# Will this change to a Trainium2 kernel pass its check?

The kernel runs 3 model parts in a row (gemma1b, dsv2, olmo1) on the 8 cores of one Trainium2 chip. It is written with Tile and Bass and kept as a source tree under src/, which a build step joins into one file. The check builds it, runs it in the instruction-level simulator with the race detector on, and compares the outputs with a reference. The source before the change passes.

## The change

~~~diff
--- a/src/common/softmax.py
+++ b/src/common/softmax.py
@@ -1,22 +1,24 @@
 from src.common.kit import ACT, ALU, F32
 from src.common.ops import activate, rowmax, ts
-def row_softmax(k, name, parts, ready, scale):
-    n, stats, last = parts[0][0].shape[0], [], None
-    top, total = k.sb.tiny(f"{name}_top", [n, len(parts)], F32), k.sb.tiny(f"{name}_sum", [n, len(parts)], F32)
-    k.dve.wait(ready)
-    for i, (s, _, _) in enumerate(parts):
-        last = rowmax(k, top[:, i : i + 1], s)
-    k.dve.wait(last)
-    a = ts(k.dve, top[:], top[:], -scale, ALU.mult)
-    k.act.wait(a)
-    for i, (s, e, _) in enumerate(parts):
-        read = activate(k, e, s, ACT.Exp, scale=scale, bias=top[:, i : i + 1], accum=total[:, i : i + 1])
-        stats.append(read)
+def row_softmax(k, name, parts, scale):
+    top, total = k.sb.tiny(f"{name}_top", [128, len(parts)], F32), k.sb.tiny(f"{name}_sum", [128, len(parts)], F32)
+    column = lambda t, i, s: t[0 : s.shape[0], i : i + 1]
+    maxima = []
+    for i, (s, ready, _, _) in enumerate(parts):
+        k.dve.wait(ready)
+        maxima.append(rowmax(k, column(top, i, s), s))
+    for i, (s, _, _, _) in enumerate(parts):
+        k.dve.wait(maxima[i])
+        maxima[i] = ts(k.dve, column(top, i, s), column(top, i, s), -scale, ALU.mult)
+    reads = []
+    for i, (s, _, e, _) in enumerate(parts):
+        k.act.wait(maxima[i])
+        reads.append(activate(k, e, s, ACT.Exp, scale=scale, bias=column(top, i, s), accum=column(total, i, s)))
     done = []
-    for i, (_, e, p) in enumerate(parts):
-        k.dve.wait(stats[i])
-        a = k.dve.done(k.nc.vector.reciprocal(total[:, i : i + 1], total[:, i : i + 1]))
+    for i, (s, _, e, p) in enumerate(parts):
+        k.dve.wait(reads[i])
+        a = k.dve.done(k.nc.vector.reciprocal(column(total, i, s), column(total, i, s)))
         k.dve.wait(a)
-        done.append(ts(k.dve, p, e, total[:, i : i + 1], ALU.mult))
-    return done, read
+        done.append(ts(k.dve, p, e, column(total, i, s), ALU.mult))
+    return done, reads
 
--- a/src/dsv2/attend.py
+++ b/src/dsv2/attend.py
@@ -8,8 +8,12 @@
     mm(k, s, sb["qn"][:, h, q], sb["kn"][:, h, 0:keys], True, False)
     mm(k, s, sb["q_rot"][rot, q], sb["k_rot"][rot, 0:keys], False, False)
     t = mm(k, s[:, keys - 128 : keys], k.c["ident"], k.c["tri"], False, True, mark=True)
+    k.m["d_scores", g, h] = (s, t, sb[f"d_prob{g}"][:, h, :], sb[f"d_probn{g}"][:, h, :])
+def softmax(k, g, banks):
     k.act.wait(k.m["y", 2].read if g else None)
-    k.m["d_prob", g, h], k.banks.free[bank] = row_softmax(k, f"d{g}{h}", [(s, sb[f"d_prob{g}"][:, h, :], sb[f"d_probn{g}"][:, h, :])], t, SCALE)
+    done, reads = row_softmax(k, f"d{g}", [k.m["d_scores", g, 0], k.m["d_scores", g, 1]], SCALE)
+    for h in (0, 1):
+        k.m["d_prob", g, h], k.banks.free[banks[h]] = done[h], reads[h]
 def turn_probs(k, g, h, bank):
     sb = k.sb
     k.pe.wait(k.m["d_prob", g, h], k.banks.free[bank])
--- a/src/dsv2/config.py
+++ b/src/dsv2/config.py
@@ -3,6 +3,7 @@
 SCALE = 0.093819419
 HIDDEN = [(128 * j, min(128, FF - 128 * j)) for j in range(6)]
 PAD = 128 * 6 - FF
+LAST = 64
 GROUPS = ((0, 48), (48, 80), (128, 128))
 def half(g):
     return divmod(GROUPS[g][0], 128)
--- a/src/dsv2/inputs.py
+++ b/src/dsv2/inputs.py
@@ -2,7 +2,7 @@
 from src.common.consts import Batch
 from src.common.kit import BF
 from src.common.stream import tiles
-from src.dsv2.config import FF, HIDDEN, PAD
+from src.dsv2.config import FF, HIDDEN, LAST, PAD
 def load_small(k):
     batch = Batch(k, k.pool, "dsv2_small")
     for name in ("cos", "sin"):
@@ -24,7 +24,9 @@
         k.m["d_pad"] = k.pool.done(k.nc.gpsimd.memset(k.sb[name][:, 16 * FF : 16 * FF + PAD], 0.0))
 def load_down(k, after):
     down, n = k.ins["dsv2_w_down"], HIDDEN[-1][1]
+    k.pool.wait(after, k.pool.last)
+    zeros = k.pool.done(k.nc.gpsimd.memset(k.sb["d_down"][32:LAST, 5, :], 0.0))
     for j in range(5):
         k.m.setdefault("d_down", []).append(k.stream.load(k.sb["d_down"][:, j : j + 1, :], tiles(down, j, j + 1), after))
-    k.m["d_down"].append(k.stream.load(k.sb["d_down"][0:n, 5, :], down[640:684, :], after))
+    k.m["d_down"].append(k.stream.load(k.sb["d_down"][0:n, 5, :], down[640:684, :], zeros))
 
--- a/src/dsv2/mlp.py
+++ b/src/dsv2/mlp.py
@@ -1,6 +1,6 @@
 from src.common.kit import ACT, ALU
 from src.common.ops import act_copy, activate, copy, mm, tt
-from src.dsv2.config import FF, GROUPS, HIDDEN, half
+from src.dsv2.config import FF, GROUPS, HIDDEN, LAST, half
 def _product(k, g, j, w, bank):
     (_, n), (h, c0), h0 = GROUPS[g], half(g), HIDDEN[j][0]
     k.pe.wait(k.m["d_pad"], k.m[w], k.m["xg", h], k.banks.free[bank])
@@ -8,11 +8,15 @@
         t = mm(k, k.banks.acc(bank, 128, n), k.sb[w][:, FF * kt + h0 : FF * kt + h0 + 128], k.sb[f"xg{h}"][:, kt // 2, 128 * (kt % 2) + c0 : 128 * (kt % 2) + c0 + n],
                kt == 0, kt == 15, mark=kt == 15)
     return t
+def zero_rows(k):
+    for g in range(3):
+        k.pool.wait(k.pool.last)
+        k.m["d_zeros"] = k.pool.done(k.nc.gpsimd.memset(k.sb[f"d_hid{g}"][32:LAST, 5, :], 0.0))
 def up_tile(k, g, j, banks):
     sb, (c0, n), size = k.sb, GROUPS[g], HIDDEN[j][1]
     for w, bank, out in (("d_gate", banks[0], sb["d_a"]), ("d_up", banks[1], sb[f"d_hid{g}"])):
         t = _product(k, g, j, w, bank)
-        k.dve.wait(t, k.m["r2", half(g)[0]], k.m.get("d_a free"))
+        k.dve.wait(t, k.m["r2", half(g)[0]], k.m.get("d_a free"), k.m["d_zeros"])
         k.m["d_ab", g] = k.banks.free[bank] = tt(k.dve, out[0:size, j, 0:n], k.banks.acc(bank, size, n), sb["r2"][0:size, c0 : c0 + n], ALU.mult)
 def act(k, g):
     sb, n, size = k.sb, GROUPS[g][1], HIDDEN[-1][1]
@@ -30,8 +34,9 @@
     k.pe.wait(k.m["d_down"], k.m["d_hid", g], k.banks.free[bank])
     for s in range(4):
         m = 2 * (4 * quad + s) + i
-        for j, (_, size) in enumerate(HIDDEN):
-            t = mm(k, y[:, s, :], sb["d_down"][0:size, j, 128 * m : 128 * m + 128], sb[f"d_hid{g}"][0:size, j, :], j == 0, j == 5, mark=j == 5)
+        for j in range(6):
+            rows = slice(0, LAST if j == 5 else 128)
+            t = mm(k, y[:, s, :], sb["d_down"][rows, j, 128 * m : 128 * m + 128], sb[f"d_hid{g}"][rows, j, :], j == 0, j == 5, mark=j == 5)
     lane = k.act if on_act else k.dve
     lane.wait(t)
     out = src[:, 4 * quad : 4 * quad + 4, i, :]
--- a/src/gemma1b/attend.py
+++ b/src/gemma1b/attend.py
@@ -9,7 +9,11 @@
     mm(k, s, k.c["ident"][0:n, 0:n], sb["mask"][0:n, a, :], True, False)
     for half in (0, 1):
         t = mm(k, s, sb["qT"][:, half, 128 * a : 128 * a + n], sb["kT"][:, half, :], False, half == 1, mark=half == 1)
-    k.m["prob", a], k.banks.free[bank] = row_softmax(k, f"g{a}", [(s, sb["prob"][0:n, a, :], sb["probn"][0:n, a, :])], t, SCALE)
+    k.m["scores", a] = (s, t, sb["prob"][0:n, a, :], sb["probn"][0:n, a, :])
+def softmax(k, banks):
+    (k.m["prob", 0], k.m["prob", 1]), reads = row_softmax(k, "g", [k.m["scores", 0], k.m["scores", 1]], SCALE)
+    for bank, read in zip(banks, reads):
+        k.banks.free[bank] = read
 def turn_probs(k, a, bank):
     sb, n = k.sb, ROWS[a]
     k.pe.wait(k.m["prob", a], k.banks.free[bank])
--- a/src/schedule.py
+++ b/src/schedule.py
@@ -60,12 +60,13 @@
     qkv.turn_rotated(k, "k", 2, 0)
     qkv.rotate(k, "q", 1, 0)
     qkv.turn_rotated(k, "q", 0, 1)
-    attend.scores(k, 0, 2)
     qkv.values(k, 1)
     qkv.project(k, "v", 2)
     inputs.load_up(k, "w_up", 6, 9, k.pe.last)
+    attend.scores(k, 0, 2)
     qkv.turn_rotated(k, "q", 1, 0)
     attend.scores(k, 1, 3)
+    attend.softmax(k, (2, 3))
     qkv.values(k, 2)
     turn_x.own_x(k, 6)
     inputs.load_down(k, 0, 2, k.pe.last)
@@ -75,6 +76,7 @@
 def gemma1b_out(k):
     consts.turn_gains(k, 6)
     fold.turn_tables(k, 7)
+    warm(k, 8, 5)
     d_inputs.load_kv(k, [k.m["mix"], k.m["kr", "q", 1], k.m["xo"]])
     d_inputs.load_tiles(k, "w_q", 0, 4)
     out.w_o(k, 0)
@@ -89,8 +91,8 @@
     d_inputs.load_tiles(k, "w_lift", 0, 4)
     d_inputs.load_tiles(k, "w_o", 0, 16)
     d_inputs.pad(k, done)
-    for name in ("gate", "up"):
-        for k0 in (0, 4, 8, 12):
+    for name, tiles in (("gate", (0, 4, 8, 12)), ("up", (0, 4))):
+        for k0 in tiles:
             d_inputs.load_up(k, name, k0, k0 + 4, done)
 UP = ((0, 2), (1, 3))
 def gemma1b_down(k, g, banks=(0, 1, 2)):
@@ -126,7 +128,6 @@
     act_tables.use(k, "gelu")
     mlp.late_act(k, 2)
     act_tables.use(k, "exp")
-    gemma1b_down(k, 2)
 def queries(k, g, banks):
     for part, bank in zip((2, 0, 1), banks):
         project.query_tile(k, g, part, bank)
@@ -140,18 +141,29 @@
     lift.values(k, g, d)
     lift.scale_keys(k, g, 0, a)
     lift.scale_keys(k, g, 1, b)
+def turn_keys(k, banks, *halves):
+    for n in halves:
+        o_keys.turn_half(k, n // 2, n % 2, banks[n % 2], n % 2 == 1)
+        if n % 2 and n // 2 < 4:
+            o_inputs.load_keys(k, n // 2 + 2, k.m["keys read", n // 2])
 def dsv2_attention(k):
     project.latents(k, 0, 4)
     project.rotate_keys(k, 0, 3)
     queries(k, 0, (5, 6, 7))
-    finish.rows(k, 0, (0, 1))
+    gemma1b_down(k, 2)
+    finish.rows(k, 0, (3, 4))
     project.latents(k, 1, 4)
     project.rotate_keys(k, 1, 3)
     queries(k, 1, (5, 6, 7))
     finish.rows(k, 1, (0, 1))
+    for k0 in (8, 12):
+        d_inputs.load_up(k, "up", k0, k0 + 4, k.m["kvT", 1])
+    d_inputs.load_down(k, k.m["folded"])
+    k.m["kT free"] = k.m["up done", 2]
     lift_half(k, 0, (4, 5, 2, 3))
     d_attend.scores(k, 0, 0, 6)
     d_attend.scores(k, 0, 1, 7)
+    d_attend.softmax(k, 0, (6, 7))
     lift_half(k, 1, (4, 5, 0, 1))
     d_attend.turn_probs(k, 0, 0, 2)
     d_attend.turn_probs(k, 0, 1, 3)
@@ -159,6 +171,7 @@
     d_attend.mix(k, 0, 1, 7)
     d_attend.scores(k, 1, 0, 4)
     d_attend.scores(k, 1, 1, 5)
+    d_attend.softmax(k, 1, (4, 5))
     finish.start(k, 2, 0)
     finish.end(k, 2, 1)
     d_attend.turn_probs(k, 1, 0, 2)
@@ -166,26 +179,27 @@
     d_attend.mix(k, 1, 0, 6)
     d_attend.mix(k, 1, 1, 7)
     finish.rows(k, 2, (0, 1))
+    for c in (0, 1):
+        o_inputs.load_keys(k, c, [k.m["query", 1, 1], k.m["down", 2]])
+    warm(k, 6, 2)
     d_out.w_o(k, 0, 4)
     d_out.residual(k, 0, 4)
+    turn_keys(k, (6, 7), 0)
     d_out.send(k, 0, 0)
     d_out.w_o(k, 1, 5)
     d_out.residual(k, 1, 5)
+    turn_keys(k, (6, 7), 1)
     d_out.send(k, 1, 1)
+    turn_keys(k, (6, 7), 2, 3)
     o_project.prepare(k)
+    d_mlp.zero_rows(k)
 def stream_for_olmo1(k):
-    d_inputs.load_down(k, [k.m["folded"], k.m["kvT", 1]])
-    k.m["kT free"] = k.m["up done", 2]
-    for c in (0, 1):
-        o_inputs.load_keys(k, c, [k.m["xg", 0], k.m["down", 2]])
     for i in range(3):
         for k0 in (0, 8):
-            o_inputs.load_projection(k, i, k0, k0 + 8, ())
-def turn_keys(k, banks, *halves):
-    for n in halves:
-        o_keys.turn_half(k, n // 2, n % 2, banks[n % 2], n % 2 == 1)
-        if n % 2 and n // 2 < 4:
-            o_inputs.load_keys(k, n // 2 + 2, k.m["keys read", n // 2])
+            o_inputs.load_projection(k, i, k0, k0 + 8, k.m["xg", 0] if i + k0 == 0 else ())
+    free = [k.m["d_out", 1], k.m["xg", 1]]
+    for part in (2, 3, 4):
+        o_inputs.load_values(k, part, free)
 def dsv2_mlp_and_olmo1(k):
     up = lambda g, j: d_mlp.up_tile(k, g, j, UP[j % 2])
     def down(g, *quads, banks=(0, 1, 2, 3)):
@@ -198,14 +212,14 @@
     d_mlp.act(k, 0)
     up(1, 0)
     down(0, 0, 1, 2, 3, banks=(4, 5, 6, 7))
-    turn_keys(k, (4, 5), 0, 1)
+    turn_keys(k, (4, 5), 4, 5)
     up(1, 1)
-    turn_keys(k, (4, 5), 2, 3)
+    turn_keys(k, (4, 5), 6, 7)
     up(1, 2)
     d_mlp.finish(k, 0, 6)
     o_project.send(k)
     up(1, 3)
-    turn_keys(k, (4, 5), 4, 5)
+    turn_keys(k, (4, 5), 8, 9)
     up(1, 4)
     up(1, 5)
     d_mlp.act(k, 1)
@@ -218,14 +232,14 @@
         o_project.project(k, i, 5)
     o_project.token_scales(k, 4)
     down(1, 2, 3)
-    turn_keys(k, (6, 7), 6, 7)
+    turn_keys(k, (6, 7), 10)
     o_project.rotate(k, 4, 5)
-    turn_keys(k, (6, 7), 8, 9)
+    turn_keys(k, (6, 7), 11)
     up(2, 1)
-    turn_keys(k, (6, 7), 10, 11)
-    for part in (2, 3, 4, 5, 0, 1):
-        o_inputs.load_values(k, part, [k.m["d_out", 1], k.m["xg", 1], k.m["keys read", 5] if part == 0 else None])
-    o_inputs.load_wo(k, ())
+    for part in (0, 1):
+        o_inputs.load_values(k, part, k.m["keys read", 5])
+    o_inputs.load_wo(k, k.m["y1b", 0])
+    o_inputs.load_values(k, 5, k.m["d_y", 1].read)
     o_attend.scores(k, 0, 96, 4)
     up(2, 2)
     o_attend.turn_scores(k, 4, 5, 6)
~~~

## Review

The diff reorders many calls in src/schedule.py: loads of w_up, d_down, keys and values move, and softmax now takes both score banks together. This look at lines 50 to 129 of src/schedule.py asks which calls stand before the moved ones and which banks they use.

~~~text
$ cat -n src/schedule.py | sed -n '50,129p'
50	    qkv.turn_rotated(k, "k", 0, 0)
51	    tables.build(k, "q", 1)
52	    qkv.project(k, "v", 0)
53	    qkv.rotate(k, "k", 2, 0)
54	    qkv.turn_rotated(k, "k", 1, 1)
55	    qkv.rotate(k, "q", 0, 1)
56	    qkv.values(k, 0)
57	    qkv.project(k, "v", 1)
58	    inputs.load_up(k, "w_up", 0, 3, k.pe.last)
59	    inputs.load_up(k, "w_up", 3, 6)
60	    qkv.turn_rotated(k, "k", 2, 0)
61	    qkv.rotate(k, "q", 1, 0)
62	    qkv.turn_rotated(k, "q", 0, 1)
63	    attend.scores(k, 0, 2)
64	    qkv.values(k, 1)
65	    qkv.project(k, "v", 2)
66	    inputs.load_up(k, "w_up", 6, 9, k.pe.last)
67	    qkv.turn_rotated(k, "q", 1, 0)
68	    attend.scores(k, 1, 3)
69	    qkv.values(k, 2)
70	    turn_x.own_x(k, 6)
71	    inputs.load_down(k, 0, 2, k.pe.last)
72	    attend.turn_probs(k, 0, 4)
73	    attend.turn_probs(k, 1, 5)
74	    attend.mix(k, 7)
75	def gemma1b_out(k):
76	    consts.turn_gains(k, 6)
77	    fold.turn_tables(k, 7)
78	    d_inputs.load_kv(k, [k.m["mix"], k.m["kr", "q", 1], k.m["xo"]])
79	    d_inputs.load_tiles(k, "w_q", 0, 4)
80	    out.w_o(k, 0)
81	    for g in range(3):
82	        out.residual(k, g, (1, 6, 7)[g], 0)
83	    act_tables.use(k, "gelu")
84	def stream_for_dsv2(k):
85	    done = [k.m["x1", 2], k.m["y_attn"]]
86	    d_inputs.load_tiles(k, "w_q", 4, 10, k.m["hT", 0])
87	    inputs.load_down(k, 2, 7)
88	    d_inputs.load_tiles(k, "w_q", 10, 16)
89	    d_inputs.load_tiles(k, "w_lift", 0, 4)
90	    d_inputs.load_tiles(k, "w_o", 0, 16)
91	    d_inputs.pad(k, done)
92	    for name in ("gate", "up"):
93	        for k0 in (0, 4, 8, 12):
94	            d_inputs.load_up(k, name, k0, k0 + 4, done)
95	UP = ((0, 2), (1, 3))
96	def gemma1b_down(k, g, banks=(0, 1, 2)):
97	    for c in range(3):
98	        mlp.down_part(k, g, c, banks[c], c == 1)
99	def gemma1b_mlp(k):
100	    up = lambda g, j: mlp.up_tile(k, g, j, UP[j % 2])
101	    late = lambda j: mlp.late_tile(k, 2, j, UP[j % 2])
102	    for j in range(7):
103	        up(0, j)
104	        for i in {1: (0, 1), 2: (2, 3), 3: (4, 5), 4: (6, 7), 5: (8,)}.get(j, ()):
105	            fold.fold_tile(k, "wkv", i)
106	    for j in range(7):
107	        up(1, j)
108	        if j > 1:
109	            fold.fold_tile(k, "wq", 2 * j - 4), fold.fold_tile(k, "wq", min(2 * j - 3, 8))
110	    gemma1b_down(k, 0, (4, 5, 6))
111	    act_tables.use(k, "exp")
112	    gemma1b_down(k, 1, (7, 4, 5))
113	    fold.fold_lift(k)
114	    late(0), late(1)
115	    finish.start(k, 0, 7)
116	    late(2)
117	    finish.end(k, 0, 4)
118	    late(3)
119	    finish.send(k, 0, 5)
120	    late(4)
121	    finish.start(k, 1, 6)
122	    late(5)
123	    finish.end(k, 1, 7)
124	    late(6)
125	    finish.send(k, 1, 4)
126	    act_tables.use(k, "gelu")
127	    mlp.late_act(k, 2)
128	    act_tables.use(k, "exp")
129	    gemma1b_down(k, 2)
~~~

The lines showed banks 2 and 3 for scores, and gate and up loads of four tile groups behind d_inputs.pad. The diff defers two up loads and adds a memset of d_down, memsets of the d_hid tiles and waits with lists. This look at src/dsv2/inputs.py, named in the diff, asks which tiles these loads write and what they wait for.

~~~text
$ cat -n src/dsv2/inputs.py | sed -n '1,30p'
1	import concourse.bass as bass
2	from src.common.consts import Batch
3	from src.common.kit import BF
4	from src.common.stream import tiles
5	from src.dsv2.config import FF, HIDDEN, PAD
6	def load_small(k):
7	    batch = Batch(k, k.pool, "dsv2_small")
8	    for name in ("cos", "sin"):
9	        batch.load(k.sb.tiny(f"d_{name}", [128, 2, 32], BF)[:], k.ins[f"dsv2_{name}"].rearrange("(i p) c -> p i c", p=128))
10	    k.m["dsv2_small"] = batch.mark()
11	def load_kv(k, after=()):
12	    kv, raw = tiles(k.ins["dsv2_w_kv"], 0, 16), k.sb["d_wkv_raw"]
13	    k.m["d_wkv_raw"] = [k.stream.load(raw[:, :, 0:128], kv[:, :, bass.ds((k.sp_pid // 2) * 128, 128)], after),
14	                        k.stream.load(raw[:, :, 128:192], kv[:, :, 512:576])]
15	def load_tiles(k, name, k0, k1, after=()):
16	    out = {"w_q": "d_wq_raw", "w_lift": "d_lift", "w_o": "d_wo"}[name]
17	    k.m.setdefault(("loaded", out), []).append(k.stream.load(k.sb[out][:, k0:k1, :], tiles(k.ins[f"dsv2_{name}"], k0, k1), after))
18	def load_up(k, name, k0, k1, after):
19	    out = k.sb[f"d_{name}"][:, FF * k0 : FF * k1].rearrange("p (k c) -> p k c", c=FF)
20	    k.m.setdefault(f"d_{name}", []).append(k.stream.load(out, tiles(k.ins[f"dsv2_w_{name}"], k0, k1), after))
21	def pad(k, after):
22	    k.pool.wait(after)
23	    for name in ("d_gate", "d_up"):
24	        k.m["d_pad"] = k.pool.done(k.nc.gpsimd.memset(k.sb[name][:, 16 * FF : 16 * FF + PAD], 0.0))
25	def load_down(k, after):
26	    down, n = k.ins["dsv2_w_down"], HIDDEN[-1][1]
27	    for j in range(5):
28	        k.m.setdefault("d_down", []).append(k.stream.load(k.sb["d_down"][:, j : j + 1, :], tiles(down, j, j + 1), after))
29	    k.m["d_down"].append(k.stream.load(k.sb["d_down"][0:n, 5, :], down[640:684, :], after))
~~~

Answered: load_up writes slices of d_gate and d_up, pad zeroes their tails, and load_down writes d_down rows 0 to 43 of slot 5. Placement is not shown there. This grep over src asks where d_down, d_hid, d_up, kT and the tiles around them are placed and which file holds the memory plan.

~~~text
$ grep -rnE '"?(d_down|d_up|d_hid|kT)\b|d_hid\{|sb\.(place|at|put|alloc)|def (tiny|place|load|wait|done)' src
src/olmo1/inputs.py:3:def load_keys(k, chunk, after):
src/olmo1/inputs.py:6:def load_projection(k, i, k0, k1, after):
src/olmo1/inputs.py:9:def load_values(k, part, after):
src/olmo1/inputs.py:13:def load_wo(k, after):
src/olmo1/plan.py:2:def place(k):
src/olmo1/plan.py:4:    row("B", 0, ("o_kT", [128, 96, 128], BF), ("o_w", [128, 16, 768], BF))
src/olmo1/attend.py:5:    k.pe.wait(k.m["o_q"], k.m["o_kT"], k.banks.free[bank] if first == 0 else None)
src/olmo1/attend.py:7:        k.m["o_S"] = mm(k, k.banks.acc(bank, 128, 1, pair), k.sb["o_kT"][:, pair, :], k.sb["o_q"][:, pair : pair + 1], True, True, mark=pair == last - 1)
src/olmo1/keys.py:10:    out, src = sb["o_kT"][:, pair : pair + 8, :].rearrange("p a s -> p (a s)"), k.banks.turn(bank, 128, 1024)
src/olmo1/keys.py:12:    lane.wait(t, k.m["kT free"])
src/olmo1/keys.py:14:    k.m.setdefault("o_kT", []).append(e)
src/gemma1b/inputs.py:12:def load_x(k):
src/gemma1b/inputs.py:15:def load_qkv(k, name):
src/gemma1b/inputs.py:17:def load_tables(k):
src/gemma1b/inputs.py:19:def load_out(k):
src/gemma1b/inputs.py:23:def load_up(k, name, k0, k1, after=()):
src/gemma1b/inputs.py:26:def load_down(k, k0, k1, after=()):
src/gemma1b/inputs.py:35:def load_small(k):
src/gemma1b/plan.py:4:def place(k):
src/gemma1b/plan.py:12:             ("kT", [128, 2, 384], BF), ("qT", [128, 2, 192], BF), ("v", [128, 3, 256], BF), ("t1", [128, 2, 256], F32),
src/gemma1b/attend.py:7:    k.pe.wait(k.m["kT"], k.m["qT"][a], k.m["own"], k.banks.free[bank])
src/gemma1b/attend.py:11:        t = mm(k, s, sb["qT"][:, half, 128 * a : 128 * a + n], sb["kT"][:, half, :], False, half == 1, mark=half == 1)
src/schedule.py:26:        inputs.load_up(k, "w_gate", k0, k0 + 3)
src/schedule.py:58:    inputs.load_up(k, "w_up", 0, 3, k.pe.last)
src/schedule.py:59:    inputs.load_up(k, "w_up", 3, 6)
src/schedule.py:66:    inputs.load_up(k, "w_up", 6, 9, k.pe.last)
src/schedule.py:71:    inputs.load_down(k, 0, 2, k.pe.last)
src/schedule.py:87:    inputs.load_down(k, 2, 7)
src/schedule.py:94:            d_inputs.load_up(k, name, k0, k0 + 4, done)
src/schedule.py:177:    d_inputs.load_down(k, [k.m["folded"], k.m["kvT", 1]])
src/schedule.py:178:    k.m["kT free"] = k.m["up done", 2]
src/common/finished.py:13:    def done(self):
src/common/arena.py:20:    def tiny(self, name, shape, dtype):
src/common/stream.py:8:    def load(self, out, in_, after=()):
src/common/lanes.py:9:    def done(self, inst):
src/common/lanes.py:14:    def wait(self, *marks):
src/common/consts.py:27:    def load(self, out, in_):
src/common/consts.py:32:def load_first(k):
src/common/consts.py:49:def load_second(k):
src/dsv2/inputs.py:6:def load_small(k):
(59 lines in all)
~~~

The grep showed that plan.py files with row calls place memory, o_kT with o_w in row B at 0, and that keys.py line 12 waits for kT free, set at src/schedule.py line 178. The grep was cut before src/dsv2/plan files. This one over src asks for every row offset and tile shape.

~~~text
$ grep -rnE '(row\(|\(".*\[[0-9a-zA-Z, *+]+\], (BF|F32|FP8|F8)\)|d_hid|def row)' src
src/olmo1/project.py:6:    temp = sb.tiny("o_rot_t", [128, 128], F32)
src/olmo1/project.py:10:    k.m["o_rot"] = stt(dve, sb.tiny("o_rot", [128, 128], BF)[:], k.c["swap128"], k.g["sin"], temp[:], ALU.mult, ALU.add)
src/olmo1/project.py:11:    k.m["ones_f"] = k.pool.done(k.nc.gpsimd.memset(sb.tiny("ones_f", [128, 1], F32)[:], 1.0))
src/olmo1/project.py:30:    scale = sb.tiny("o_scale", [128, 48], F32)
src/olmo1/plan.py:4:    row("B", 0, ("o_kT", [128, 96, 128], BF), ("o_w", [128, 16, 768], BF))
src/olmo1/plan.py:5:    row("B", 24576 + 8192, ("y2_all", [48, 8, 256], BF))
src/olmo1/plan.py:6:    row("C", 0, ("o_keys", [128, 2, 16, 128], BF))
src/olmo1/plan.py:7:    at = row("C", 0, ("o_v0", [128, 64, 128], BF), ("y1T", [128, 8, 2, 48], BF), ("o_c", [128, 16, 48], BF), ("o_sq", [128, 16, 48], BF),
src/olmo1/plan.py:8:             ("o_mix", [128, 8, 2, 48], BF))
src/olmo1/plan.py:10:    row("D", 36864, ("o_v1", [128, 16, 128], BF))
src/olmo1/plan.py:11:    at = row("D", 46272, ("o_v2", [128, 16, 128], BF), ("o_wo", [128, 16, 256], BF))
src/olmo1/plan.py:13:    at = row("D", 40960, ("o_e", [96, 128], F32), ("o_p", [96, 128], BF), ("o_pT", [128, 96], BF), ("o_qk", [128, 4, 48], BF),
src/olmo1/plan.py:14:             ("o_vT", [128, 96], F32), ("o_q", [128, 96], BF), ("o_qxk", [128, 96], F32))
src/olmo1/plan.py:16:    row("D", 25600, ("o_cg", [128, 16, 48], BF))
src/olmo1/plan.py:17:    row("D", 31232, ("o_s", [128, 96], F32))
src/olmo1/out.py:9:    y2 = sb.tiny("y2b", [128, 2, 48], BF)
src/olmo1/out.py:12:def rows(k, bank):
src/olmo1/out.py:13:    tok = k.sb.tiny("y2_tok", [48, 256], BF)
src/main.py:30:    nc.sync.dma_start(out=outs[1][0:128, :], in_=row("y1_all0"))
src/main.py:31:    nc.sync.dma_start(out=outs[2][:, :], in_=row("y2_all"))
src/main.py:32:    nc.sync.dma_start(out=outs[1][128:256, :], in_=row("y1_all1"))
src/gemma1b/turn_x.py:21:        sb.tiny("x_ssq", [128, 3], F32)
src/gemma1b/plan.py:6:    row("A", 0, ("x_tok", [128, 3, 1152], BF), ("xT", [128, 9, 384], BF), ("w_k", [128, 9, 256], BF), ("w_v", [128, 9, 256], BF),
src/gemma1b/plan.py:7:        ("w_q", [128, 9, 256], BF), ("w_o", [128, 8, 1152], BF))
src/gemma1b/plan.py:8:    row("B", 0, ("w_gate", [128, KT * FF + PAD], BF), ("w_up", [128, KT * FF + PAD], BF), ("w_down", [128, 7, 1152], BF))
src/gemma1b/plan.py:9:    row("C", 22656, ("junk", [128, 3, 1152], BF), ("x48", [48, 1152], BF))
src/gemma1b/plan.py:10:    at = row("D", 0, ("mask", [128, 2, 384], BF), ("cos", [128, 3, 128], BF), ("sin", [128, 3, 128], BF), ("head_gains", [1, 512], BF),
src/gemma1b/plan.py:11:             ("ck", [128, 3, 256], F32), ("sk", [128, 3, 256], F32), ("cq", [128, 2, 256], F32), ("sq", [128, 2, 256], F32),
src/gemma1b/plan.py:12:             ("kT", [128, 2, 384], BF), ("qT", [128, 2, 192], BF), ("v", [128, 3, 256], BF), ("t1", [128, 2, 256], F32),
src/gemma1b/plan.py:13:             ("t2", [128, 2, 256], F32), ("kr", [128, 2, 256], BF), ("prob", [128, 2, 384], F32), ("probn", [128, 2, 384], BF),
src/gemma1b/plan.py:14:             ("probT", [128, 3, 192], BF))
src/gemma1b/plan.py:15:    at = row("D", at, ("mix_src", [128, 8, 2, 24], BF), ("mix", [128, 8, 2, 24], BF), ("cos_q", [128, 2, 128], BF), ("sin_q", [128, 2, 128], BF))
src/gemma1b/plan.py:17:    at = row("D", 32768, ("xo", [128, KT, OWN], BF), ("x1", [128, KT, OWN], F32))
src/gemma1b/plan.py:19:        at = row("D", at, (f"nsq{slot}", [128, KT, EACH], BF), (f"yg{slot}", [128, KT, EACH], F32), (f"x1g{slot}", [128, KT, EACH], F32))
src/gemma1b/plan.py:21:        at = row("D", at, (f"h_src{g}", [128, KT, EACH], BF), (f"yr_src{g}", [128, KT + 2, EACH], BF))
src/gemma1b/plan.py:22:    at = row("D", at, ("y0_tok", [16, 1152], BF))
src/gemma1b/plan.py:25:        row("D", BLOCK * g, (f"hT{g}", [128, 8, KT, EACH], BF), (f"hid{g}", [128, 7, 128], BF), (f"y_src{g}", [128, 8, KT, EACH], BF),
src/gemma1b/plan.py:27:    row("D", BLOCK * 2 + 2304 + 1792, ("gate2", [128, 7, 128], BF))
src/gemma1b/plan.py:28:    row("D", BLOCK * GROUPS, ("act1", [128, 2, 128], BF))
src/gemma1b/finish.py:27:def rows(k, g, banks):
(78 lines in all)
~~~

The listing gave o_kT at B 0, o_w after it, w_gate, w_up and w_down in the same row, o_keys at C 0, and o_v0, o_v1, o_v2, o_wo at C 0 and D offsets, but no dsv2 rows because it was cut. This grep over src/dsv2/plan.py asks for all lines of that plan.

~~~text
$ grep -rnE . src/dsv2/plan.py
1:from src.common.kit import BF, F32
2:from src.dsv2.config import FF, GROUPS, PAD
3:def place(k):
4:    row = k.sb.row
5:    row("C", 0, ("d_wq", [128, 9, 384], BF), ("d_wkv", [128, 9, 192], BF), ("d_lift", [128, 4, 512], BF), ("d_wo", [128, 16, 256], BF),
6:        ("d_down", [128, 6, 2048], BF))
7:    row("C", 27264, ("d_wq_raw", [128, 16, 384], BF), ("d_wkv_raw", [128, 16, 192], BF))
8:    row("A", 0, ("d_gate", [128, 16 * FF + PAD], BF), ("d_up", [128, 16 * FF + PAD], BF))
9:    at = row("D", 43712, *((f"yr{h}", [128, 8, 11, 16], BF) for h in (0, 1)),
10:             *((f"kvT{h}", [128, 512], BF) for h in (0, 1)), *((f"kv_src{h}", [128, 64], BF) for h in (0, 1)),
11:             *((f"k_raw{h}", [128, 128], BF) for h in (0, 1)))
12:    at = row("D", at, ("qn", [128, 2, 256], BF), ("q_raw", [128, 256], BF), ("q_rot", [128, 256], BF), ("d_t1", [128, 128], F32),
13:        ("d_t2", [128, 128], F32), ("d_cosT", [128, 256], BF), ("d_sinT", [128, 256], BF), ("d_mix_src", [128, 2, 128], BF),
14:        ("k_rot", [128, 256], BF), ("kn", [128, 2, 256], BF), ("fold", [128, 384], F32))
15:    assert k.sb.at["fold"] == 58304 and at <= 60096
16:    row("D", 60096, ("x2", [128, 2, 256], F32))
17:    row("D", 0, ("lat_sq0", [128, 4, 128], BF), ("lat_r0", [128, 128], F32), ("d_prob0", [128, 2, 128], F32), ("d_probn0", [128, 2, 128], BF),
18:        ("d_probT0", [128, 2, 128], BF), ("d_v", [128, 2, 256], BF), ("d_mix0", [128, 8, 2, 128], BF))
19:    row("D", 8704, ("lat_sq1", [128, 4, 128], BF), ("lat_r1", [128, 128], F32), ("d_probn1", [128, 2, 256], BF), ("d_probT1", [128, 2, 256], BF))
20:    row("D", 13312, ("d_mix1", [128, 8, 2, 128], BF))
21:    row("D", 17408, ("xg1", [128, 8, 258], BF), ("d_prob1", [128, 2, 256], F32))
22:    row("D", 27136, ("xg0", [128, 8, 258], BF), ("xg_src", [128, 2, 258], BF))
23:    row("D", 12288, ("x2_sq", [128, 2, 256], BF))
24:    row("D", 0, ("r2", [128, 256], F32), ("d_a", [128, 6, 128], BF))
25:    row("D", 3584, ("y1_tok", [128, 2, 256], BF), *((f"d_hid{g}", [128, 6, n], BF) for g, (_, n) in enumerate(GROUPS)), ("y1b", [128, 2, 256], BF))
26:    row("D", 8704, *((f"d_y_src{g}", [128, 8, 2, n], BF) for g, (_, n) in enumerate(GROUPS)))
27:    for g, place_ in enumerate((58560, 43712, 32768)):
28:        row("D", place_, (f"d_y_dst{g}", [128, 8, 2, GROUPS[g][1]], BF))
29:    row("B", 24576, ("y1_all0", [128, 8, 256], BF), ("y1_all1", [128, 8, 256], BF))
~~~

Answered: d_hid0 to d_hid2 start at D 4608 (3584 plus 1024 of y1_tok), inside d_mix0, and d_down slot 5 lies at C 43136, over d_wkv_raw. The new memsets must follow those readers. The diff uses k.pool.last and k.pool.done, so this look asks what src/common/lanes.py records and waits for.

~~~text
$ cat -n src/common/lanes.py | sed -n '1,50p'
1	class Mark:
2	    def __init__(self, sem, value):
3	        self.sem, self.value = sem, value
4	class Lane:
5	    def __init__(self, tc, eng, name):
6	        self.eng, self.name = eng, name
7	        self.sem = tc.alloc_semaphore(f"lane_{name}")
8	        self.count, self.seen = 0, {}
9	    def done(self, inst):
10	        inst.then_inc(self.sem, 1)
11	        self.count += 1
12	        self.last = Mark(self.sem, self.count)
13	        return self.last
14	    def wait(self, *marks):
15	        want = {}
16	        for m in flat(marks):
17	            if m.value > max(want.get(id(m.sem), (0,))[0], self.seen.get(id(m.sem), 0)):
18	                want[id(m.sem)] = (m.value, m.sem)
19	        for key, (value, sem) in want.items():
20	            self.eng.wait_ge(sem, value)
21	            self.seen[key] = value
22	def flat(marks):
23	    for m in marks:
24	        if m is None:
25	            continue
26	        if isinstance(m, (list, tuple)):
27	            yield from flat(m)
28	        else:
29	            yield m
~~~

The diff puts zero_rows after d_out.send, o_project.prepare and d_out.w_o, and its memsets overlap d_mix0 in the printed plan. This look at src/dsv2/out.py asks which engine reads d_mix0 and what the sends wait for on the Pool lane.

~~~text
$ cat -n src/dsv2/out.py | sed -n '1,60p'
1	import concourse.bass as bass
2	from src.common.kit import ALU, F32, I32, X
3	from src.common.norms import over_tokens, squares
4	from src.common.ops import copy, mm, rsqrt, tt
5	from src.dsv2.config import YT
6	def _cols(g):
7	    return slice(128 * g, 128 * g + 128)
8	def w_o(k, g, bank):
9	    sb = k.sb
10	    k.pe.wait(k.m["d_mix", g], k.m["loaded", "d_wo"], k.banks.free[bank])
11	    for m in (0, 1):
12	        for j in range(16):
13	            k.m["d_out", g] = mm(k, k.banks.acc(bank, 128, 128, 128 * m), sb["d_wo"][:, j, 128 * m : 128 * m + 128],
14	                                 sb[f"d_mix{g}"][:, j // 2, j % 2, :], j == 0, j == 15, mark=j == 15)
15	def residual(k, g, bank):
16	    sb, dve = k.sb, k.dve
17	    shape = lambda a: a.rearrange("p (r o t) -> p r o t", r=8, o=1)
18	    dve.wait(k.m["d_out", g], k.m["gains"])
19	    for m in (0, 1):
20	        x = sb[f"yr{g}"][:, :, bass.ds((k.dve_pid * 2 + m) % YT, 1), :]
21	        a = tt(dve, shape(sb["x2"][:, m, _cols(g)]), shape(k.banks.acc(bank, 128, 128, 128 * m)), x, ALU.add)
22	    k.banks.free[bank] = k.m["x2", g] = a
23	    dve.wait(a)
24	    e = tt(dve, sb["xg_src"][:, g, 0:256].rearrange("p (m t) -> p m t", m=2), sb["x2"][:, :, _cols(g)], over_tokens(k.g["d_m"], 128), ALU.mult)
25	    k.m["xg_src", g] = e
26	    k.m["x2_sq", g] = squares(k, sb["x2"][:, :, _cols(g)], a, sb["x2_sq"][:, :, _cols(g)])
27	def send(k, g, bank):
28	    sb = k.sb
29	    k.pe.wait(k.m["x2_sq", g], k.m["ones"], k.banks.free[bank])
30	    for m in (0, 1):
31	        t = mm(k, k.banks.acc(bank, 128, 1), sb["x2_sq"][:, m, _cols(g)], sb["ones"][:, 0:1], m == 0, m == 1, mark=m == 1)
32	    k.dve.wait(t)
33	    a = k.banks.free[bank] = copy(k.dve, sb["xg_src"].bitcast(F32)[:, g, 128:129], k.banks.acc(bank, 128, 1))
34	    before = [k.m["y0b", 2], k.m["y0_rows", 2].read] if g else []
35	    k.m["xg", g] = k.exchange.gather(sb[f"xg{g}"].bitcast(I32)[:], sb["xg_src"].bitcast(I32)[:, g, :], "R p c -> S p R c", after=[a, k.m["xg_src", g], *before])
36	def token_scales(k, g, bank):
37	    sb = k.sb
38	    total, scale = sb.tiny(f"x2_total{g}", [128, 1], F32), sb.tiny(f"x2_scale{g}", [128, 1], F32)
39	    k.dve.wait(k.m["xg", g])
40	    parts = sb[f"xg{g}"].bitcast(F32)[:, :, 128:129].rearrange("p r c -> p c r")
41	    a = k.dve.done(k.nc.vector.tensor_reduce(out=total[:], in_=parts, axis=X, op=ALU.add))
42	    k.act.wait(a, k.m["eps"])
43	    a = rsqrt(k, scale[:], scale[:], total[:], 1.0 / 2048, sb["eps"][:])
44	    k.pe.wait(a, k.m["ident_f"], k.banks.free[bank])
45	    t = mm(k, k.banks.acc(bank, 128, 128), scale[:].to_broadcast([128, 128]), sb["ident_f"][:], True, True, mark=True)
46	    k.dve.wait(t)
47	    k.m["r2", g] = k.banks.free[bank] = copy(k.dve, sb["r2"][:, _cols(g)], k.banks.acc(bank, 128, 128))
~~~

Answered: Lane.wait emits waits on the in-order engine, done counts one semaphore per lane, w_o reads d_mix on PE, and d_out.send gathers through k.exchange after DVE marks. Open: Pool order against d_mix0 readers, the moved loads, and mark names. This grep asks where the marks folded, query, y1b, d_y, kvT, down and up done are set, and what warm is.

~~~text
$ grep -rnE '"folded"\]|"query"|"y1b", ?[g0-9]*\] ?=|"d_y", ?[g0-9]*\]|"kvT", ?[gh0-9]*\] ?=|"down", ?g|"up done"|def warm|def act\(|"keys read"|kT free|row_softmax\(|_top"|"loaded",|d_zeros|"d_hid", g\] ?=|"d_scores' src
src/olmo1/keys.py:8:    k.m["keys read", chunk] = t
src/olmo1/keys.py:12:    lane.wait(t, k.m["kT free"])
src/gemma1b/mlp.py:26:    k.m["up done", g] = t
src/gemma1b/mlp.py:54:        k.m["down", g] = t
src/gemma1b/attend.py:12:    k.m["prob", a], k.banks.free[bank] = row_softmax(k, f"g{a}", [(s, sb["prob"][0:n, a, :], sb["probn"][0:n, a, :])], t, SCALE)
src/schedule.py:177:    d_inputs.load_down(k, [k.m["folded"], k.m["kvT", 1]])
src/schedule.py:178:    k.m["kT free"] = k.m["up done", 2]
src/schedule.py:188:            o_inputs.load_keys(k, n // 2 + 2, k.m["keys read", n // 2])
src/schedule.py:227:        o_inputs.load_values(k, part, [k.m["d_out", 1], k.m["xg", 1], k.m["keys read", 5] if part == 0 else None])
src/common/warm.py:2:def warm(k, n, bank):
src/common/softmax.py:3:def row_softmax(k, name, parts, ready, scale):
src/common/softmax.py:5:    top, total = k.sb.tiny(f"{name}_top", [n, len(parts)], F32), k.sb.tiny(f"{name}_sum", [n, len(parts)], F32)
src/dsv2/inputs.py:17:    k.m.setdefault(("loaded", out), []).append(k.stream.load(k.sb[out][:, k0:k1, :], tiles(k.ins[f"dsv2_{name}"], k0, k1), after))
src/dsv2/mlp.py:17:def act(k, g):
src/dsv2/mlp.py:26:        k.m["d_hid", g] = k.m["d_a free"] = tt(k.dve, hid, sb["d_a"][rows, tiles, 0:n], hid, ALU.mult)
src/dsv2/mlp.py:42:        k.m["d_y", g] = k.exchange.scatter(sb[f"d_y_dst{g}"][:], src[:], "R p S i t -> S p R i t", after=parts)
src/dsv2/mlp.py:46:    k.pe.wait(k.m["d_y", g], k.banks.free[bank])
src/dsv2/mlp.py:51:    k.m["y1b", g] = k.banks.free[bank] = tt(k.dve, sb["y1b"][:, :, cols], y, sb["x2"][:, :, cols], ALU.add)
src/dsv2/project.py:19:    k.m["kvT", g] = k.exchange.gather(sb[f"kvT{g}"][:].rearrange("p (r t) -> p r t", r=8), sb[f"kv_src{g}"][:], "R p t -> S p R t", after=[e])
src/dsv2/project.py:34:    k.m["query", g, part] = k.banks.free[bank] = e
src/dsv2/project.py:49:    k.m["q_rot", g] = _rotate(k, k.sb["q_rot"][:, _cols(g)], k.sb["q_raw"][:, _cols(g)], k.m["query", g, 2], bank, g, k.c["swap64"])
src/dsv2/fold.py:13:    dve.wait(k.m.get(f"d_{what}_raw"), k.m.get(("loaded", f"d_{what}_raw")), k.m["gains"], k.m.get("folded"))
src/dsv2/fold.py:22:    k.m["folded"] = k.m[f"d_{what}"] = a
src/dsv2/fold.py:24:    k.dve.wait(k.m["loaded", "d_lift"], k.m["gains"])
src/dsv2/fold.py:42:    k.m["folded"] = t
src/dsv2/attend.py:6:    k.pe.wait([(k.m["kn", i, h], k.m["k_rot", i]) for i in range(g + 1)], k.m["query", g, h], k.m["q_rot", g], k.banks.free[bank])
src/dsv2/attend.py:12:    k.m["d_prob", g, h], k.banks.free[bank] = row_softmax(k, f"d{g}{h}", [(s, sb[f"d_prob{g}"][:, h, :], sb[f"d_probn{g}"][:, h, :])], t, SCALE)
src/dsv2/out.py:10:    k.pe.wait(k.m["d_mix", g], k.m["loaded", "d_wo"], k.banks.free[bank])
~~~

The diff passes zeros, marks and lists to stream.load. Before this the plan showed the overlaps only. This grep over src/common/stream.py asks which engine issues stream loads and how each waits.

~~~text
$ grep -rnE 'wait\(|wait_ge|def |dma_start|then_inc|self\.(lane|eng|sem|count)|Mark\(' src/common/stream.py
2:def tiles(dram, k0, k1, p=128):
5:    def __init__(self, k, depth=16):
6:        self.k, self.depth, self.count = k, depth, 0
8:    def load(self, out, in_, after=()):
10:        sp.wait(after)
11:        turn, slot = divmod(self.count, self.depth)
12:        self.count += 1
14:            sp.wait(Mark(self.ring[slot], 16 * turn))
15:        sp.eng.dma_start(out=out, in_=in_).then_inc(self.ring[slot], 16)
16:        return Mark(self.ring[slot], 16 * (turn + 1))
~~~

Answered: stream.load issues on SP, in order, through a ring of 16 semaphores; scatter and gather make d_y and kvT; folded is set in fold.py lines 22 and 42. Open: the engine of the gather, warm, key turns and the marks behind folded. This grep over src/common asks for waits and engines of the exchange, warm and banks.

~~~text
$ grep -rnE 'exchange|gpsimd|k\.pool|pool\.|def gather|def scatter|def _|self\.wait|wait\(|banks?\.free|range\(n\)' src/common
src/common/finished.py:2:    def __init__(self, k):
src/common/finished.py:4:        self.lanes = (k.pe, k.act, k.dve, k.pool, k.sp)
src/common/finished.py:8:        lane.wait(arrival)
src/common/warm.py:3:    k.pe.wait(k.m["ones"], k.banks.free[bank])
src/common/warm.py:5:    for _ in range(n):
src/common/warm.py:7:    k.banks.free[bank] = t
src/common/kit.py:4:from src.common.exchange import Exchange
src/common/kit.py:15:    def __init__(self, tc, ins, outs):
src/common/kit.py:21:        self.pool = Lane(tc, nc.gpsimd, "pool")
src/common/kit.py:26:        self.exchange = Exchange(self)
src/common/arena.py:6:    def __init__(self, nc):
src/common/arena.py:35:    def __getitem__(self, name):
src/common/banks.py:3:    def __init__(self, nc):
src/common/stream.py:5:    def __init__(self, k, depth=16):
src/common/stream.py:10:        sp.wait(after)
src/common/stream.py:14:            sp.wait(Mark(self.ring[slot], 16 * turn))
src/common/lanes.py:2:    def __init__(self, sem, value):
src/common/lanes.py:5:    def __init__(self, tc, eng, name):
src/common/lanes.py:14:    def wait(self, *marks):
src/common/consts.py:25:    def __init__(self, k, lane, name):
src/common/consts.py:42:        k.m[name] = k.pool.done(nc.gpsimd.memset(sb.tiny(name, [128, 128], BF)[:], value))
src/common/consts.py:43:    k.m["eps"] = k.pool.done(nc.gpsimd.memset(sb.tiny("eps", [128, 1], F32)[:], 1e-6))
src/common/consts.py:46:    k.dve.wait(k.m["consts"])
src/common/consts.py:50:    batch, at = Batch(k, k.pool, "consts2"), 0
src/common/consts.py:62:    k.pe.wait(k.m["consts"], k.m["consts2"], k.banks.free[bank])
src/common/consts.py:65:    k.dve.wait(t)
src/common/consts.py:67:    k.m["gains"] = k.banks.free[bank] = copy(k.dve, g[:, 27:rows], src[:, 27:rows])
src/common/ops.py:23:    k.act.wait(t)
src/common/exchange.py:5:    def __init__(self, k):
src/common/exchange.py:8:    def _send(self, after, out, in_, **word):
src/common/exchange.py:9:        pool = self.k.pool
src/common/exchange.py:10:        pool.wait(after)
src/common/exchange.py:13:        trigger = pool.eng.remote_dma_broadcast_einops(out, in_, remote_sem=arrived, local_sem=read, **word)
src/common/exchange.py:15:        mark.read = Mark(read, pool.eng.remote_dma_broadcast_local_sem_inc)
src/common/exchange.py:22:            self.k.m["prime_src"] = self.k.pool.done(self.k.nc.gpsimd.memset(sb.tiny("prime_src", [128, 2], F32)[:], 0.0))
src/common/exchange.py:25:    def gather(self, out, in_, word, after=()):
src/common/exchange.py:27:    def scatter(self, out, in_, word, after=()):
src/common/softmax.py:6:    k.dve.wait(ready)
src/common/softmax.py:9:    k.dve.wait(last)
src/common/softmax.py:11:    k.act.wait(a)
(46 lines in all)
~~~

The Pool memset in load_down waits only for folded and the last Pool mark, and its bytes lie partly in d_wkv_raw. The earlier grep pointed to src/dsv2/fold.py lines 13, 22 and 42. This read asks which engine reads d_wkv_raw and whether the final folded mark is behind that read.

~~~text
$ cat -n src/dsv2/fold.py | sed -n '1,43p'
1	from src.common.kit import ALU, BF, F32
2	from src.common.ops import copy, stt, ts, turn
3	def _pairs(out, src, temp):
4	    if out.shape[1] == 192:
5	        return [(out, src, temp)]
6	    by_head = lambda a: a.rearrange("p (h c) -> p h c", h=2)
7	    return [(by_head(out[:, 0:256]), by_head(src)[:, :, 0:128], by_head(temp)[:, :, 0:128]),
8	            (by_head(out[:, 256:384]), by_head(src)[:, :, 128:192], by_head(temp)[:, :, 128:192])]
9	def fold_tile(k, what, j):
10	    sb, dve, g = k.sb, k.dve, k.g["d_a"]
11	    dest, raw, n = sb[f"d_{what}"], sb[f"d_{what}_raw"], {"wkv": 192, "wq": 384}[what]
12	    temp = sb["fold"][:, 0:n]
13	    dve.wait(k.m.get(f"d_{what}_raw"), k.m.get(("loaded", f"d_{what}_raw")), k.m["gains"], k.m.get("folded"))
14	    if j < 7:
15	        a = ts(dve, temp, raw[:, j + 9, :], g[:, j + 9 : j + 10], ALU.mult)
16	        dve.wait(a)
17	    for out, src, t in _pairs(dest[:, j, :], raw[:, j, :], temp):
18	        if j < 7:
19	            a = stt(dve, out, src, g[:, j : j + 1], t, ALU.mult, ALU.add)
20	        else:
21	            a = ts(dve, out, src, g[:, j : j + 1], ALU.mult)
22	    k.m["folded"] = k.m[f"d_{what}"] = a
23	def fold_lift(k):
24	    k.dve.wait(k.m["loaded", "d_lift"], k.m["gains"])
25	    for j in range(4):
26	        k.m["d_lift"] = ts(k.dve, k.sb["d_lift"][:, j, :], k.sb["d_lift"][:, j, :], k.g["d_c"][:, j : j + 1], ALU.mult)
27	def turn_tables(k, bank):
28	    wide = k.sb["fold"][:].bitcast(BF)[:, 0:512].rearrange("p (a b c d) -> p a b c d", a=2, b=2, c=4)
29	    k.pool.wait(k.m["dsv2_small"])
30	    for at, name in enumerate(("cos", "sin")):
31	        for i in (0, 1):
32	            a = copy(k.pool, wide[:, at, i], k.sb[f"d_{name}"][:, i, :].unsqueeze(1).to_broadcast([128, 4, 32]))
33	    k.pe.wait(a, k.banks.free[bank])
34	    for at in (0, 1):
35	        for i in (0, 1):
36	            src = wide[:, at, i].rearrange("p a b -> p (a b)")
37	            t = turn(k, k.banks.turn(bank, 128, 128, 256 * at + 128 * i), src, k.c["ident"], mark=i == 1)
38	    k.act.wait(t)
39	    from_psum = lambda name, at: k.act.done(k.nc.scalar.copy(k.sb[name][:], k.banks.turn(bank, 128, 256, at)))
40	    from_psum("d_cosT", 0)
41	    k.m["d_tables"] = k.banks.free[bank] = from_psum("d_sinT", 256)
42	    k.m["folded"] = t
~~~

Answered: exchange sends wait on Pool, warm waits for its free bank, and folded ends as a DVE mark of the raw readers. Open: the diff moves the scores of bank 2 behind project of v 2, whose values call comes later. This grep over src/gemma1b/qkv.py asks which banks project and values use and when they are freed.

~~~text
$ grep -rnE 'bank|def |wait' src/gemma1b/qkv.py
6:def _mm(k, what, i, kt):
12:    return mm(k, k.banks.acc(BANK[what, i], n, 256), x, w, kt == 0, kt == KT - 1, mark=kt == KT - 1)
13:def keys(k, kt):
14:    k.pe.wait(k.m["xT"][kt], k.m["w_k"], [k.banks.free[BANK["k", i]] for i in range(3)])
17:def project(k, what, i):
18:    k.pe.wait(k.m["xT"], k.m[f"w_{what}"], k.banks.free[BANK[what, i]])
21:def values(k, i):
22:    bank = BANK["v", i]
23:    k.act.wait(k.m["proj", "v", i], k.m["r"])
24:    e = activate(k, k.sb["v"][:, i, :], k.banks.acc(bank, 128, 256), ACT.Copy, scale=k.sb["x_r"][:, i : i + 1])
25:    k.banks.free[bank] = e
27:def _rows(what, i):
29:def rotate(k, what, i, slot):
33:    src, at = k.banks.acc(BANK[what, i], n, 256), i + 3 * (what == "q")
35:    k.act.wait(k.m["proj", what, i], k.m.get("junk"))
37:    k.act.wait(a, k.m["ew"])
39:    dve.wait(a, k.m["table", what], k.m.get(("t free", slot)))
44:    k.banks.free[BANK[what, i]] = a
45:    pool.wait(a, k.m.get(("kr free", slot)))
48:def turn_rotated(k, what, i, slot):
49:    sb, n, bank = k.sb, _rows(what, i), BANK[what, i]
50:    k.pe.wait(k.m["kr", what, i], k.banks.free[bank])
52:        t = turn(k, k.banks.turn(bank, 128, n, n * half), sb["kr"][0:n, slot, 128 * half : 128 * half + 128], k.c["ident"][0:n, 0:n], mark=half == 1)
54:    k.dve.wait(t)
55:    e = copy(k.dve, sb[f"{what}T"][:, :, 128 * i : 128 * i + n], k.banks.turn(bank, 128, 2 * n).rearrange("p (h t) -> p h t", h=2))
56:    k.banks.free[bank] = e
~~~

qkv.py waits on the free mark of BANK[what, i], but the lines printed do not give the BANK numbers, so the bank of v 2 and q 1 stays open. The Pool memsets, the early key loads and the later d_up loads have ordering marks in lines that were read, some through engine order. Does the changed kernel pass the check?

## Verdict

1. The change pads the last down tile to 64 rows with zeros, joins the softmaxes, and moves loads, key turns and gemma's last down product.
2. The d_down memset lies at C 43136, over d_wkv_raw. fold.py lines 13 to 22 read it on DVE; Pool waits for folded, and SP waits for zeros before the load. SP already waited for kvT 1 in the load_up ahead.
3. The d_hid memsets lie inside d_mix0 (D 4608 to 8704). out.py lines 10 to 14 read that on PE; residual on DVE waits for d_out, and send(1) makes Pool wait for later DVE marks (exchange.py line 10) before zero_rows. DVE waits for d_zeros before writing d_hid.
4. o_keys (C 0 to 8192) covers d_wq and the start of d_wkv. The query 1, 1 mark is set by the last query_tile, likely behind the latents products too. o_kT waits for up done 2; both are set before the key turns.
5. Part 0 and 1 of o_v0 wait for keys read 5; parts 2 to 4 wait for d_out 1 and xg 1. The part offsets were not read and likely match.
6. Heaviest and open: gemma scores 0 keeps bank 2 without a fresh free mark until the joint softmax, and v 2 is pending. A shared BANK number would let scores overwrite v 2 before values reads it; the order of uses makes separate banks likely.
7. No cycle was found on SP or Pool. The kernel likely passes.

Forecast: passes.

## The check

~~~text
tile_stack_gemma1b_dsv2_olmo1.py: 42 modules, 1578 lines
Relative error of output 0 in the simulator: 4.993e-03
Relative error of output 1 in the simulator: 6.618e-03
Relative error of output 2 in the simulator: 7.546e-03
1 passed
~~~

## What the pass rests on

The check passed with relative errors of at most 7.546e-03, so the bank question of gemma scores did not fire. The choice for the removal is the wait on zeros in load_down, since the Pool memset and the SP load both write rows 32 to 43 of slot 5 of d_down. Does anything else order those two writes?

In src/dsv2/inputs.py the last load of load_down writes rows 0 to 43 of d_down slot 5, and the new Pool memset writes rows 32 to 63 of it. The wait on zeros makes SP start the load after the memset. With after instead, the load is given just folded, a DVE mark that says nothing of this memset, and the kvT 1 wait ahead covers a gather that Pool issued before it. The two writes to rows 32 to 43 should be unordered, and the race detector should report them.

~~~diff
--- a/src/dsv2/inputs.py
+++ b/src/dsv2/inputs.py
@@ -28,5 +28,5 @@
     zeros = k.pool.done(k.nc.gpsimd.memset(k.sb["d_down"][32:LAST, 5, :], 0.0))
     for j in range(5):
         k.m.setdefault("d_down", []).append(k.stream.load(k.sb["d_down"][:, j : j + 1, :], tiles(down, j, j + 1), after))
-    k.m["d_down"].append(k.stream.load(k.sb["d_down"][0:n, 5, :], down[640:684, :], zeros))
+    k.m["d_down"].append(k.stream.load(k.sb["d_down"][0:n, 5, :], down[640:684, :], after))
 
~~~

Data race: the race detector should stop the run with a RaceCondition between the Pool memset of d_down rows 32 to 63 and the SP load of rows 0 to 43 in slot 5.

~~~text
tile_stack_gemma1b_dsv2_olmo1.py: 42 modules, 1578 lines
E   concourse.bass_interp.WorkerRaceCondition: Worker process crashed during simulation: 1 (exit code 1), 2 (exit code 1), 3 (exit code 1), 4 (exit code 1), 5 (exit code 1), 6 (exit code 1), 7 (exit code 1)
E   Worker 1 raised bass_rust.RaceCondition: Single-core race (core 0)
E   WRITE(timed_kernel/d_down_159) without proper synchronization with prior op WRITE(timed_kernel/d_down_159) which is Pool instruction #43, but this WRITE is only synchronized with Pool instructions through #40. The current op is SDMA packets on HWDGE queue of SP (qSPDynamicHW) engines 0,1,2,3,4,5,6,7,8,9,10 (#41 on engine 0).
E   Prior Instruction I-2103 :  PL Memset wait:S[lane_pool]>=24 out=[dt.bfloat16@timed_kernel/d_down_159_set+403456:[[12288, 32], [1, 2048]]] mode=Const constant=0  update:S[lane_pool]++1 layer=timed_kernel
E   Current Instruction I-2116 :  SP DMACopy wait:S[stream9]>=32 out=[dt.bfloat16@timed_kernel/d_down_159_set+10240:[[12288, 44], [1, 2048]]] in=[dt.bfloat16@dsv2_w_down_set+1310720:[[2048, 44], [1, 2048]]] queue=qSPDynamicHW mode=Copy oob_is_err=True cce_op=AluOpType.bypass single_packet=False ant_dge_precooked=True  update:S[stream9]+=16 layer=timed_kernel
E   Prior WRITE AP: PhysicalAccessPattern(ap=[[12288, 32], [1, 2048]], offset=403456, dtype=dt.bfloat16, dynamic_ap_info=None, memref='timed_kernel/d_down_159', memsetref='timed_kernel/d_down_159_set', shape_register=None, bass_ap=None)
E   Current WRITE AP: PhysicalAccessPattern(ap=[[12288, 44], [1, 2048]], offset=10240, dtype=dt.bfloat16, dynamic_ap_info=None, memref='timed_kernel/d_down_159', memsetref='timed_kernel/d_down_159_set', shape_register=None, bass_ap=None)
E   Shadow view of prior WRITE:1196
E   Shadow view of current WRITE:1325
E   Prior Instruction Traceback:
E     File "test_sim_stack_gemma1b_dsv2_olmo1.py", line 1161, in test_tile_stack_gemma1b_dsv2_olmo1
E       _rtest()
E     File "test_sim_stack_gemma1b_dsv2_olmo1.py", line 867, in test_tile_stack_gemma1b_dsv2_olmo1
E       _ret = tile_stack_gemma1b_dsv2_olmo1_kernel(tc, ins, outs)
E     File "src/main.py:25, in tile_stack_gemma1b_dsv2_olmo1_kernel
E       schedule__run(k)
E     File "src/schedule.py:269, in schedule__run
E       schedule__dsv2_attention(k)
E     File "src/schedule.py:161, in schedule__dsv2_attention
E       dsv2_inputs__load_down(k, k.m["folded"])
E     File "src/dsv2/inputs.py:28, in dsv2_inputs__load_down
E       zeros = k.pool.done(k.nc.gpsimd.memset(k.sb["d_down"][32:dsv2_config__LAST, 5, :], 0.0))
E   Current Instruction Traceback:
E     File "test_sim_stack_gemma1b_dsv2_olmo1.py", line 1161, in test_tile_stack_gemma1b_dsv2_olmo1
E       _rtest()
E     File "test_sim_stack_gemma1b_dsv2_olmo1.py", line 867, in test_tile_stack_gemma1b_dsv2_olmo1
E       _ret = tile_stack_gemma1b_dsv2_olmo1_kernel(tc, ins, outs)
E     File "src/main.py:25, in tile_stack_gemma1b_dsv2_olmo1_kernel
E       schedule__run(k)
E     File "src/schedule.py:269, in schedule__run
E       schedule__dsv2_attention(k)
E     File "src/schedule.py:161, in schedule__dsv2_attention
E       dsv2_inputs__load_down(k, k.m["folded"])
E     File "src/dsv2/inputs.py:31, in dsv2_inputs__load_down
E       k.m["d_down"].append(k.stream.load(k.sb["d_down"][0:n, 5, :], down[640:684, :], after))
E     File "src/common/stream.py:15, in load
E       sp.eng.dma_start(out=out, in_=in_).then_inc(self.ring[slot], 16)
E   caused by RuntimeError: in instruction I-2116: OpDebugInfo(OpDebugInfoData { op_name: None, tensorizer_id: None, filename: Some("tile_stack_gemma1b_dsv2_olmo1.py"), lineno: Some(144), bass_funcname: Some("common_stream__Stream.load"), kernel_name: Some("test_tile_stack_gemma1b_dsv2_olmo1:timed_kernel"), 
E   (The other workers' errors are in this exception's `raised`, and on stderr.)
1 failed
~~~

## Why

In src/dsv2/inputs.py the changed load_down has two writers of d_down slot 5: a Pool memset of rows 32 to 63 and an SP load of rows 0 to 43. The load waits for zeros, the memset's mark on lane_pool, so rows 32 to 43 are written in order. The changed kernel passed; with after in place of zeros the detector raised RaceCondition: the load was synchronized with Pool through #40, the memset was #43. The runs isolate this wait alone, not the moved loads, the d_hid memsets or the joint softmax. The slot 5 load held behind folded and kvT 1 in the source before, where no memset wrote there, and behind zeros where one did; it failed with the memset present and its mark not waited for.

Read before the verdict: src/schedule.py:50-129, src/dsv2/inputs.py:1-30, src/common/lanes.py:1-50, src/dsv2/out.py:1-60, src/dsv2/fold.py:1-43.
